# Will this change to a Trainium2 kernel pass its check?

The kernel runs 3 model parts in a row (starcoder3, gmlpb, pe) on the 8 cores of one Trainium2 chip. It is written with Tile and Bass and kept as a source tree under src/, which a build step joins into one file. The check builds it, runs it in the instruction-level simulator with the race detector on, and compares the outputs with a reference. The source before the change passes.

## The change

~~~diff
--- a/src/gmlpb/layer.py
+++ b/src/gmlpb/layer.py
@@ -51,7 +51,7 @@
     pairs = [(m[f"gm_recv{b}{t}"][:], m[f"gm_part{t}"][:]) for t in range(TILES)]
     for some in (pairs[:2], pairs[2:3], pairs[3:]):
         meet.scatter_rows(*some)
-    k.rest.fill("gm_parts")
+    k.rest.fill(f"gm_parts{b}")
 def run(k):
     m = k.mem
     rows_ = lambda t: m["sc_y0" if t < TILES else "sc_y0_last"][16 * t : 16 * t + 16, :]
--- a/src/schedule.py
+++ b/src/schedule.py
@@ -16,8 +16,8 @@
     k.sends = Stream(k, "pool", k.pool, 0)
     with k.tc.manual_schedule():
         program(k)
-GAPS = {"low0": 1, "low1": 1, "gm_norm": 2, "gm_h": 3, "gm_stats00": 1, "gm_stats01": 1, "gm_stats1": 2, "gm_parts": 3}
-GAPS |= {"pe_norm": 1, "pe_h": 2}
+GAPS = {"low0": 1, "low1": 1, "gm_norm": 2, "gm_h": 3, "gm_stats00": 1, "gm_stats01": 1, "gm_stats1": 2}
+GAPS |= {"gm_parts0": 3, "gm_parts1": 2, "pe_norm": 2, "pe_h": 2}
 def program(k):
     k.rest = Rest(k, GAPS)
     setup.identity(k)
~~~

## Review

The diff renames the fill label gm_parts to gm_parts0 and gm_parts1, lowers the second from 3 to 2 and raises pe_norm from 1 to 2. Where is GAPS consumed, and which lines of src/ call rest.fill or name these labels?

~~~text
$ grep -rnE '\.fill\(|GAPS|class Rest|k\.rest|gm_parts|pe_norm|Rest\(' src
src/starcoder3/layer.py:115:        k.rest.fill("low0")
src/starcoder3/layer.py:118:        k.rest.fill("low1")
src/starcoder3/rest.py:8:class Rest:
src/pe/layer.py:26:    outs = [m["pe_h0"][:], m["pe_h1"][:], y1.all[:], *k.rest.buffers(range(2, 4))]
src/pe/layer.py:29:        k.rest.fill("pe_norm")
src/pe/layer.py:33:        k.rest.send(meet, range(2, 4))
src/pe/layer.py:35:    k.rest.fill("pe_h")
src/pe/layer.py:37:    k.rest.sums(5)
src/pe/layer.py:43:    high = [k.rest.output(range(2))] + [k.rest.output(range(t, t + 1)) for t in range(2, 5)]
src/pe/layer.py:44:    outs = recv + [m["pe_h20"][:], m["pe_h21"][:], *(one.all[:] for one in high), *k.rest.buffers(range(4, 5))]
src/pe/layer.py:46:        k.rest.send(meet, range(4, 5))
src/pe/layer.py:48:        attend.run(k, k.rest.pieces(3))
src/pe/layer.py:50:        k.rest.sums(2)
src/schedule.py:19:GAPS = {"low0": 1, "low1": 1, "gm_norm": 2, "gm_h": 3, "gm_stats00": 1, "gm_stats01": 1, "gm_stats1": 2, "gm_parts": 3}
src/schedule.py:20:GAPS |= {"pe_norm": 1, "pe_h": 2}
src/schedule.py:22:    k.rest = Rest(k, GAPS)
src/gmlpb/layer.py:24:    k.rest.fill("gm_norm")
src/gmlpb/layer.py:30:    k.rest.fill("gm_h")
src/gmlpb/layer.py:42:        k.rest.fill("gm_stats1")
src/gmlpb/layer.py:46:            k.rest.fill(f"gm_stats0{half}")
src/gmlpb/layer.py:54:    k.rest.fill("gm_parts")
src/gmlpb/layer.py:59:    outs = buffers(k, 0) + buffers(k, 1) + k.rest.buffers(range(2)) + [low.all[:]]
src/gmlpb/layer.py:64:        block(k, 1, lambda: m["gm_x"][:], meet, lambda: k.rest.send(meet, range(2)))
~~~

The grep showed GAPS passed to Rest at src/schedule.py line 22, the class at src/starcoder3/rest.py line 8, and fill calls in gmlpb, pe and starcoder3 layers. What does fill do with a label's number, and what do send, buffers, sums and output read from its progress?

~~~text
$ cat -n src/starcoder3/rest.py | sed -n '1,75p'
1	from src.common.arena import BANKS
2	from src.common.order import Ring, section
3	from src.common.parts import Parts
4	from src.common.root import Output
5	from src.starcoder3 import down
6	from src.starcoder3.config import A, B, COLS, TILES
7	PIECES = COLS - 1
8	class Rest:
9	    def __init__(self, k, gaps):
10	        self.k, self.gaps, self.made, self.sent, self.summed, self.turn = k, gaps, 0, 0, 0, 0
11	    def fill(self, gap):
12	        k, groups = self.k, range(self.made, min(self.made + self.gaps[gap], PIECES * TILES))
13	        if not groups:
14	            return
15	        self.turn += 1
16	        with section(k, f"sc_rest{self.turn}"):
17	            parts = Parts(k, Ring(BANKS["rest"]), ("act",))
18	            for g in groups:
19	                down.group(k, parts, g // PIECES, 1 + g % PIECES)
20	            parts.banks.over(k)
21	        self.made = groups.stop
22	    def buffers(self, tiles):
23	        return [self.k.mem[f"sc_high_recv{t}"][:] for t in tiles]
24	    def send(self, meet, tiles):
25	        assert tiles.stop * PIECES <= self.made
26	        down.send(self.k, meet, "high", tiles)
27	        self.sent = tiles.stop
28	    def sums(self, n):
29	        k, steps = self.k, range(self.summed, self.summed + n)
30	        assert self.sent >= (A.n if steps.stop <= PIECES else TILES)
31	        with section(k, f"sc_sums{self.summed}"):
32	            banks = Ring(BANKS["rest"])
33	            for i in steps:
34	                down.high_rows(k, (A, B)[i // PIECES], 1 + i % PIECES, banks)
35	            banks.over(k)
36	        self.summed = steps.stop
37	    def pieces(self, n):
38	        steps = range(self.summed, self.summed + n)
39	        self.summed = steps.stop
40	        return [lambda banks, i=i: down.high_rows(self.k, (A, B)[i // PIECES], 1 + i % PIECES, banks) for i in steps]
41	    def output(self, tiles):
42	        k = self.k
43	        chunk = A if tiles.start < B.first else B
44	        def rows(t):
45	            first = 16 * (t - chunk.first)
46	            return k.mem[f"sc_x1{chunk.name}"][first : first + 16, 512:]
47	        out = k.outs[0][128 * tiles.start : 128 * tiles.stop, 512:]
48	        return Output(k, f"y0_high{tiles.start}", rows, 512 * PIECES, out, tiles)
~~~

Rest.fill runs down.group for the next gaps[label] groups capped at PIECES times TILES, and Rest.send asserts on made. The gmlpb grep showed block at line 64 sending range(2) and fill in line 54. In which order do the fills and the send run per block, and what surrounds them?

~~~text
$ cat -n src/gmlpb/layer.py | sed -n '1,75p'
1	from src.common.exchange import meeting
2	from src.common.order import section
3	from src.common.root import Output
4	from src.common.setup import turn_vectors, warm
5	from src.gmlpb import features, loads, positions, rows
6	from src.gmlpb.config import ROWS, TILES
7	from src.pe import enter
8	from src.pe import layer as pe_layer
9	from src.pe.config import SCALE
10	from src.starcoder3 import down
11	def vectors(k):
12	    with section(k, "gm_vectors"):
13	        turn_vectors(k, 1, 5, scaled=[("pe_b_q", SCALE)])
14	def weights(k):
15	    for b in range(2):
16	        k.stream.send(loads.w_in(k, b) + loads.w_out(k, b) + [loads.positions(k, b)])
17	    k.stream.send(loads.late_biases(k))
18	def buffers(k, b):
19	    m = k.mem
20	    return [m[f"gm_h{b}0"][:], m[f"gm_h{b}1"][:], m[f"gm_allstats{b}"][:]] + [m[f"gm_recv{b}{t}"][:] for t in range(TILES)]
21	def block(k, b, x, meet, late):
22	    m = k.mem
23	    rows.stats(k, b, x)
24	    k.rest.fill("gm_norm")
25	    rows.turn(k, b, x)
26	    for half in range(2):
27	        meet.gather(m[f"gm_h{b}{half}"][:], m[f"gm_h_own{half}"][:], "R q b t -> S q b R t")
28	    rows.add_bias(k, b, x)
29	    positions.constants(k, b)
30	    k.rest.fill("gm_h")
31	    features.gates(k, b)
32	    stats, all_ = m["gm_stats"][:].rearrange("p t s -> p (t s)"), m[f"gm_allstats{b}"][:]
33	    meet.gather(all_.rearrange("p c t s -> p c (t s)"), stats, "R p f -> S p R f")
34	    if b:
35	        late()
36	    features.values(k, b)
37	    if b == 0:
38	        down.last_low_rows(k, 3)
39	        late()
40	    if b:
41	        enter.tables(k)
42	        k.rest.fill("gm_stats1")
43	    else:
44	        for half in range(2):
45	            positions.transpose(k, 1, half)
46	            k.rest.fill(f"gm_stats0{half}")
47	    warm(k, 2, f"mix{b}", bank=3)
48	    features.normalize(k, b)
49	    features.mix(k, b)
50	    features.output(k, b)
51	    pairs = [(m[f"gm_recv{b}{t}"][:], m[f"gm_part{t}"][:]) for t in range(TILES)]
52	    for some in (pairs[:2], pairs[2:3], pairs[3:]):
53	        meet.scatter_rows(*some)
54	    k.rest.fill("gm_parts")
55	def run(k):
56	    m = k.mem
57	    rows_ = lambda t: m["sc_y0" if t < TILES else "sc_y0_last"][16 * t : 16 * t + 16, :]
58	    low = Output(k, "y0_low", rows_, 512, k.outs[0][:, 0:512], range(TILES + 1))
59	    outs = buffers(k, 0) + buffers(k, 1) + k.rest.buffers(range(2)) + [low.all[:]]
60	    with meeting(k, outs, n=len(outs) - 3) as meet:
61	        block(k, 0, lambda: m["sc_y0"][0:ROWS, :], meet, lambda: low.send(meet))
62	        pe_layer.early_loads(k)
63	        rows.collect(k, 0, "gm_x")
64	        block(k, 1, lambda: m["gm_x"][:], meet, lambda: k.rest.send(meet, range(2)))
65	    return low
~~~

Rest.fill calls down.group and Rest.send calls down.send in src/starcoder3/down.py, as rest.py lines 19 and 26 showed. Which memory, engines and waits do group, send and high_rows use?

~~~text
$ cat -n src/starcoder3/down.py | sed -n '1,60p'
1	from src.common.collect import add_parts, picker, shifted
2	from src.common.kern import OP
3	from src.common.order import section
4	from src.starcoder3.config import A, B, CHUNKS, COLS, P, ROWS, TILES, UP_BLOCKS
5	def group(k, parts, t, j):
6	    m, chunk = k.mem, A if t < B.first else B
7	    at, cols = P * (t - chunk.first), slice(512 * j, 512 * j + 512)
8	    pairs = [(m[f"sc_hid{chunk.name}{b}"][:, at : at + P], m[f"sc_wdown{b}"][:, cols]) for b in range(UP_BLOCKS)]
9	    if j == 0:
10	        parts.group(f"sc_low_part{t}", m[f"sc_low_part{t}"][:], pairs)
11	    else:
12	        parts.group(f"sc_high_part{t}", m[f"sc_high_part{t}"][:, 512 * (j - 1) : 512 * j], pairs)
13	def send(k, meet, which, tiles):
14	    pairs = [(k.mem[f"sc_{which}_recv{t}"][:], k.mem[f"sc_{which}_part{t}"][:]) for t in tiles]
15	    for some in [[pair] for pair in pairs] if which == "low" else [pairs]:
16	        meet.scatter_rows(*some)
17	def low_rows(k, bank):
18	    m, cols, rows = k.mem, slice(0, 512), 16 * (TILES - 1)
19	    received = [m[f"sc_low_recv{t}"][:] for t in range(TILES - 1)]
20	    residual = [(shifted(k, c.rows, 16 * c.first, rows), m[f"sc_x1{c.name}"][:, cols]) for c in CHUNKS]
21	    psum, summed = add_parts(k, bank, received, rows, residual)
22	    k.DVE.wait(summed)
23	    return k.DVE.mark(k.dve.tensor_copy(m["sc_y0"][:], psum))
24	def last_low_rows(k, bank):
25	    m, first = k.mem, 16 * (TILES - 1)
26	    with section(k, "sc_low_last"):
27	        psum, w = k.bank(bank)[0:ROWS, :], shifted(k, B.rows, 16 * B.first, ROWS)
28	        k.pe.matmul(psum, picker(k, TILES - 1, ROWS), m[f"sc_low_recv{TILES - 1}"][:], start=True, stop=False)
29	        k.DVE.wait(k.PE.mark(k.pe.matmul(psum, w, m["sc_x1B"][:, 0:512], start=False, stop=True)))
30	        k.DVE.mark(k.dve.tensor_copy(m["sc_y0_last"][first:ROWS, :], psum[first:ROWS, :]))
31	def high_rows(k, chunk, j, banks):
32	    m, rows, cols, bank = k.mem, chunk.rows, slice(512 * j, 512 * j + 512), banks.take(k.PE)
33	    x1 = m[f"sc_x1{chunk.name}"]
34	    received = [m[f"sc_high_recv{t}"][:, 512 * (j - 1) : 512 * j] for t in chunk.tiles]
35	    psum, summed = add_parts(k, bank, received, rows, [])
36	    k.DVE.wait(summed)
37	    point = k.DVE.mark(k.dve.tensor_tensor(x1[:, cols], psum, x1[:, cols], OP.add))
38	    banks.free(point)
39	    return point
40	assert COLS == 6
~~~

down.group reads sc_hid and sc_wdown and writes sc_high_part; the send asserts range(2) against made. rest.py line 16 opens section sc_rest{turn}. Hazards the moved group opens: sc_wdown or sc_hid overwritten too early, the part tile, PSUM banks, and the ACT order. Where are these tiles placed and until when, and who names sc_rest?

~~~text
$ grep -rnE 'sc_wdown|sc_hid|sc_high_part|sc_high_recv|sc_rest|"rest"|^(A|B|TILES|COLS|P|UP_BLOCKS|CHUNKS).* =' src
src/starcoder3/down.py:8:    pairs = [(m[f"sc_hid{chunk.name}{b}"][:, at : at + P], m[f"sc_wdown{b}"][:, cols]) for b in range(UP_BLOCKS)]
src/starcoder3/down.py:12:        parts.group(f"sc_high_part{t}", m[f"sc_high_part{t}"][:, 512 * (j - 1) : 512 * j], pairs)
src/starcoder3/down.py:34:    received = [m[f"sc_high_recv{t}"][:, 512 * (j - 1) : 512 * j] for t in chunk.tiles]
src/starcoder3/config.py:1:P = 128
src/starcoder3/config.py:6:TILES, WINDOW_TILES = 5, 4
src/starcoder3/config.py:7:UP_BLOCKS = HIDDEN // CORES // P
src/starcoder3/config.py:8:PIECE = 6
src/starcoder3/config.py:9:PIECES = KT // PIECE
src/starcoder3/config.py:10:COLS = WIDTH // 512
src/starcoder3/config.py:19:A, B = Chunk("A", 0, 2), Chunk("B", 2, 3)
src/starcoder3/config.py:20:CHUNKS = (A, B)
src/starcoder3/layer.py:65:        parts = Parts(k, Ring(BANKS["rest"]), ("act",))
src/starcoder3/kv.py:4:PSUM, TURNED = 6, 7
src/starcoder3/plan.py:25:        at(f"sc_hidA{b}", [128, 256], BF16, places["att"] + 512 * b, ("sc_upA", "gm_1"))
src/starcoder3/plan.py:26:        at(f"sc_hidB{b}", [128, 384], BF16, places["att"] + 3072 + 768 * b, ("sc_upA", "pe_in"))
src/starcoder3/plan.py:33:        at(f"sc_high_part{t}", [128, 512 * (COLS - 1)], BF16, RB + SLOT * t + 1024, ("gm_0", "pe_in"))
src/starcoder3/plan.py:34:        at(f"sc_high_recv{t}", [128, 512 * (COLS - 1)], BF16, RD + 5120 * t, ("gm_0", "end"))
src/starcoder3/plan.py:51:        at(f"sc_wdown{b}", [128, WIDTH], BF16, base + SLOT * (b % 3), (first, "gm_1"))
src/starcoder3/rest.py:7:PIECES = COLS - 1
src/starcoder3/rest.py:16:        with section(k, f"sc_rest{self.turn}"):
src/starcoder3/rest.py:17:            parts = Parts(k, Ring(BANKS["rest"]), ("act",))
src/starcoder3/rest.py:23:        return [self.k.mem[f"sc_high_recv{t}"][:] for t in tiles]
src/starcoder3/rest.py:32:            banks = Ring(BANKS["rest"])
src/starcoder3/up.py:17:        hid = m[f"sc_hid{chunk.name}{b}"][:]
src/starcoder3/up.py:19:        k.over(done, bank, f"sc_hid{chunk.name}{b}")
src/starcoder3/loads.py:34:    return whole(k, f"sc_wdown{b}", k.ins["starcoder3_w_down"][P * b : P * b + P, :])
src/pe/config.py:1:P = 128
src/pe/config.py:8:UP_BLOCKS = HIDDEN // CORES // P
src/pe/config.py:9:COLS = WIDTH // 512
src/common/kern.py:4:BF16, F32 = mybir.dt.bfloat16, mybir.dt.float32
src/common/kern.py:6:AX = mybir.AxisListType
src/common/arena.py:5:BANKS = {
src/common/arena.py:17:    "rest": (6, 7),
src/common/rows.py:2:P, OWN = 128, 16
src/gmlpb/config.py:1:P = 128
src/gmlpb/config.py:2:POSITIONS, WIDTH, HALF, CORES = 512, 512, 1536, 8
src/gmlpb/config.py:6:BLOCKS = ((0, 128), (128, 64))
src/shards.py:1:ALL = ("core_a", "core_b", "hbm")
~~~

The grep placed sc_wdown at plan.py line 51 until gm_1, sc_hidB at line 26 and sc_high_part at line 33 until pe_in. The moved group reads sc_wdown and sc_hidB in pe_norm. What are base, SLOT and places there, and how do those lifetimes end?

~~~text
$ cat -n src/starcoder3/plan.py | sed -n '1,60p'
1	from src.common.kern import BF16, F32
2	from src.starcoder3.config import A, B, CHUNKS, COLS, HEADS, KT, P, PIECE, PIECES, ROWS, TILES, TOKENS, UP_BLOCKS, WIDTH
3	SLOT = 6144
4	RA, RB, RC, RD, RE, RF, S = 0, 31232, 61952, 92672, 129536, 147968, 166400
5	def place(k, s):
6	    at = k.mem.place
7	    weights(at)
8	    first_norm(at)
9	    for i, c in enumerate(CHUNKS):
10	        at(f"sc_x1{c.name}", [c.rows, WIDTH], BF16, s + 6144 * i, ("start", "end"))
11	    s += 12288
12	    at("sc_bias_kv", [4, P], BF16, s, ("start", "sc_kv"))
13	    places = {"bias0": s, "att": s + 4096, "mix": s + 16640, "h2own": s + 20480, "end": s + 24320}
14	    attention(at, places)
15	    for g in range(PIECES):
16	        at(f"sc_h2A_own{g}", [128, PIECE, A.rows], BF16, places["bias0"] + 2048 + 384 * g, ("sc_collectA", "sc_upA"))
17	        own = (places["h2own"] + 2560, places["end"] + 3200)[g // 2] + 576 * (g % 2)
18	        at(f"sc_h2B_own{g}", [128, PIECE, B.rows], BF16, own, ("sc_collectA", "sc_upA"))
19	        at(f"sc_h2A{g}", [128, 8, PIECE, A.rows], BF16, RA + 3200 * g, ("sc_collectA", "sc_upA"))
20	        at(f"sc_h2B{g}", [128, 8, PIECE, B.rows], BF16, RA + 12800 + 4608 * g, ("sc_collectA", "sc_upB"))
21	        at(f"sc_n2A{g}", [A.rows, P * PIECE], BF16, RB + 1536 * g, ("sc_collectA", "sc_collectA"))
22	        at(f"sc_n2B{g}", [B.rows, P * PIECE], BF16, RB + SLOT + 1536 * g, ("sc_collectA", "sc_upA"))
23	    at("sc_temp2", [128, PIECE * B.rows], F32, places["att"] + 11392, ("sc_collectA", "sc_upA"))
24	    for b in range(UP_BLOCKS):
25	        at(f"sc_hidA{b}", [128, 256], BF16, places["att"] + 512 * b, ("sc_upA", "gm_1"))
26	        at(f"sc_hidB{b}", [128, 384], BF16, places["att"] + 3072 + 768 * b, ("sc_upA", "pe_in"))
27	    for t in range(TILES):
28	        part = ("sc_collectA" if t == 4 else "sc_att", "sc_att" if t < 2 else "sc_collectA")
29	        at(f"sc_part{t}", [128, WIDTH], BF16, RB + SLOT * t, part)
30	        at(f"sc_recv{t}", [128, WIDTH], BF16, RC + SLOT * t, ("sc_att", "sc_collectA"))
31	        at(f"sc_low_part{t}", [128, 512], BF16, RB + SLOT * t, ("sc_upB", "gm_0"))
32	        at(f"sc_low_recv{t}", [128, 512], BF16, RC + SLOT * t, ("sc_upA", "gm_0"))
33	        at(f"sc_high_part{t}", [128, 512 * (COLS - 1)], BF16, RB + SLOT * t + 1024, ("gm_0", "pe_in"))
34	        at(f"sc_high_recv{t}", [128, 512 * (COLS - 1)], BF16, RD + 5120 * t, ("gm_0", "end"))
35	    at("sc_affine", [128, 4, KT], F32, places["end"] + 2560, ("start", "sc_upA"))
36	    at("vec_rows1", [128, 128], BF16, places["end"] + 2944, ("start", "sc_upA"))
37	    at("sc_affine_raw", [4 * PIECES, P * PIECE], BF16, RC + 4 * SLOT + 1280, ("start", "sc_ln1"))
38	    at("sc_y0", [16 * (TILES - 1), 512], BF16, places["end"], ("gm_0", "end"))
39	    at("sc_y0_last", [ROWS, 512], BF16, places["mix"] + 2560, ("gm_0", "gm_1"))
40	    return places
41	def weights(at):
42	    for g in range(4):
43	        at(f"sc_wk{g}", [128, 6, 256], BF16, RB + SLOT * g, ("start", "sc_kv"))
44	        at(f"sc_wv{g}", [128, 6, 256], BF16, RB + SLOT * g + 3072, ("start", "sc_kv"))
45	        at(f"sc_wq{g}", [128, 6, 384], BF16, RE + 4608 * g, ("start", "sc_q"))
46	        at(f"sc_wup{g}", [128, 6, 768], BF16, RD + 9216 * g, ("start", "sc_upB"))
47	    for h in range(HEADS):
48	        at(f"sc_wo{h}", [128, WIDTH], BF16, RF + SLOT * h, ("start", "sc_collectA"))
49	    for b in range(UP_BLOCKS):
50	        base, first = (RE, "sc_att") if b < 3 else (RF, "sc_upA")
51	        at(f"sc_wdown{b}", [128, WIDTH], BF16, base + SLOT * (b % 3), (first, "gm_1"))
52	def first_norm(at):
53	    at("sc_x_0", [ROWS, WIDTH // 2], BF16, RC, ("start", "sc_ln1"))
54	    at("sc_x_1", [ROWS, WIDTH // 2], BF16, RB + 4 * SLOT, ("start", "sc_ln1"))
55	    at("sc_temp1", [128, PIECE * B.rows], F32, RC + 4 * SLOT + 3072, ("start", "sc_ln1"))
56	    at("sc_n", [ROWS, WIDTH], BF16, RC + SLOT, ("start", "sc_ln1"))
57	    own = RC + 2 * SLOT
58	    for g in range(PIECES):
59	        at(f"sc_h1A_own{g}", [128, PIECE, A.rows], BF16, own + 384 * g, ("start", "sc_kv"))
60	        at(f"sc_h1B_own{g}", [128, PIECE, B.rows], BF16, own + 1536 + 576 * g, ("start", "sc_kv"))
~~~

The first grep placed the pe_norm fill at src/pe/layer.py line 29 and sends of sc_high_part at lines 33 and 46. What runs before and after the pe_norm fill, which loads or writes stand near it, and what does early_loads (gmlpb/layer.py line 62) start?

~~~text
$ cat -n src/pe/layer.py | sed -n '1,60p'
1	from src.common.exchange import meeting
2	from src.common.kern import ACT
3	from src.common.order import Ring, section
4	from src.common.parts import Parts
5	from src.common.root import LastOutput, Output
6	from src.common.setup import idle, table, warm
7	from src.gmlpb import rows
8	from src.pe import attend, enter, loads, mlp, owned, qkv
9	from src.pe.config import COLS, TILES
10	def early_loads(k):
11	    k.stream.send([loads.tables(k), loads.w_qkv(k), loads.weights(k, "o")])
12	def late_loads(k):
13	    k.stream.send([loads.repeated(k, "pe_scales", ("ls_a", "ls_m")), loads.repeated(k, "pe_bias", ("b_o", "b_down"))])
14	    k.stream.send([loads.weights(k, "down"), loads.weights(k, "up")])
15	def send_parts(k, meet, pieces):
16	    for t, j in pieces:
17	        meet.scatter_rows((k.mem[f"pe_recv{t}{j}"][:], k.mem[f"pe_part{t}{j}"][:]))
18	def gather(k, meet, name):
19	    for half in range(2):
20	        meet.gather_turned(k.mem[f"{name}{half}"][:], k.mem[f"{name}_own{half}"])
21	def run(k, before):
22	    m = k.mem
23	    y1 = Output(k, "y1", lambda t: m["gm_y"][16 * t : 16 * t + 16, :], 512, k.outs[1][:, :], range(4))
24	    halves = [m[f"pe_out{j}"] for j in range(COLS)]
25	    y2 = LastOutput(k, halves, lambda t, cols: m[f"pe_y{cols.start // 512}"][16 * t : 16 * t + 16, :], k.outs[2], range(TILES))
26	    outs = [m["pe_h0"][:], m["pe_h1"][:], y1.all[:], *k.rest.buffers(range(2, 4))]
27	    with meeting(k, outs, n=len(outs) - 1, refills=False) as meet:
28	        rows.collect(k, 1, "gm_y")
29	        k.rest.fill("pe_norm")
30	        enter.stats(k)
31	        enter.norm(k)
32	        gather(k, meet, "pe_h")
33	        k.rest.send(meet, range(2, 4))
34	        y1.send(meet)
35	    k.rest.fill("pe_h")
36	    late_loads(k)
37	    k.rest.sums(5)
38	    for one in (*before, y1):
39	        one.write()
40	    qkv.run(k)
41	    table(k, ACT.Exp)
42	    recv = [m[f"pe_recv{t}{j}"][:] for t in range(TILES) for j in range(COLS)]
43	    high = [k.rest.output(range(2))] + [k.rest.output(range(t, t + 1)) for t in range(2, 5)]
44	    outs = recv + [m["pe_h20"][:], m["pe_h21"][:], *(one.all[:] for one in high), *k.rest.buffers(range(4, 5))]
45	    with meeting(k, outs, refills=False) as meet:
46	        k.rest.send(meet, range(4, 5))
47	        high[0].send(meet)
48	        attend.run(k, k.rest.pieces(3))
49	        send_parts(k, meet, [(t, j) for t in range(TILES) for j in range(COLS)])
50	        k.rest.sums(2)
51	        k.sends.hold([f"pe_recv{TILES - 1}{COLS - 1}"])
52	        high[1].send(meet)
53	        high[0].write()
54	        owned.base(k, 0, lambda cols: m["gm_y"][0:48, :])
55	        warm(k, 6, "pe_parts")
56	        with section(k, "pe_mid"):
57	            sums, turns, spare = Ring([0, 1]), Ring([2, 3]), Ring([4])
58	            owned.collect_attention(k, sums)
59	            idle(k, 8, spare)
60	            owned.norm(k, turns)
~~~

The lifetimes in plan.py name phases gm_1 and pe_in, and a group run in pe_norm lies beyond gm_1 if those phases are strict. Which pe and gmlpb tiles are placed with at( from the gm_1 or pe_in phase, and what orders a new tile after the old readers?

~~~text
$ grep -rnE 'pe_in"|"gm_1"|def at|PHASES|def over|SLOT\b.*=|^R[A-Z] *=|^R[A-Z],' src
src/starcoder3/layer.py:47:def attention(k):
src/starcoder3/q.py:51:    def over(self):
src/starcoder3/plan.py:3:SLOT = 6144
src/starcoder3/plan.py:4:RA, RB, RC, RD, RE, RF, S = 0, 31232, 61952, 92672, 129536, 147968, 166400
src/starcoder3/plan.py:25:        at(f"sc_hidA{b}", [128, 256], BF16, places["att"] + 512 * b, ("sc_upA", "gm_1"))
src/starcoder3/plan.py:26:        at(f"sc_hidB{b}", [128, 384], BF16, places["att"] + 3072 + 768 * b, ("sc_upA", "pe_in"))
src/starcoder3/plan.py:33:        at(f"sc_high_part{t}", [128, 512 * (COLS - 1)], BF16, RB + SLOT * t + 1024, ("gm_0", "pe_in"))
src/starcoder3/plan.py:39:    at("sc_y0_last", [ROWS, 512], BF16, places["mix"] + 2560, ("gm_0", "gm_1"))
src/starcoder3/plan.py:51:        at(f"sc_wdown{b}", [128, WIDTH], BF16, base + SLOT * (b % 3), (first, "gm_1"))
src/starcoder3/plan.py:68:def attention(at, places):
src/pe/plan.py:6:    at("pe_wqkv", [128, KT, 384], BF16, RC, ("gm_1", "pe_in"))
src/pe/plan.py:7:    at("pe_wo", [128, 1, WIDTH], BF16, RC + 2 * SLOT, ("gm_1", "pe_att"))
src/pe/plan.py:8:    at("pe_wup", [128, KT, 512], BF16, RE + 8192, ("pe_in", "pe_mlp"))
src/pe/plan.py:9:    at("pe_wdown", [128, UP_BLOCKS, WIDTH], BF16, RF, ("pe_in", "pe_mlp"))
src/pe/plan.py:12:    at("pe_rot_raw", [128, 2, TILES, 32], BF16, RC + 2 * SLOT + 4096, ("gm_1", "pe_in"))
src/pe/plan.py:13:    at("pe_rot_wide", [128, 2, TILES, 128], BF16, RC + 2 * SLOT + 4480, ("gm_1", "pe_in"))
src/pe/plan.py:14:    at("pe_cos", [128, TOKENS], BF16, RC + 4 * SLOT, ("gm_1", "pe_in"))
src/pe/plan.py:15:    at("pe_sin", [128, TOKENS], BF16, RC + 4 * SLOT + 1024, ("gm_1", "pe_in"))
src/pe/plan.py:16:    at("pe_n", [ROWS, 512], BF16, places["h2own"], ("pe_in", "pe_in"))
src/pe/plan.py:18:        at(f"pe_h_own{i}", [128, HALF, ROWS], BF16, places["h2own"] + 1024 + 384 * i, ("pe_in", "pe_in"))
src/pe/plan.py:20:        at(f"pe_h{i}", [128, 8, HALF, ROWS], BF16, RA + 3072 * i, ("pe_in", "pe_in"))
src/pe/plan.py:22:    at("pe_q", [128, TOKENS], BF16, s, ("pe_in", "pe_att"))
src/pe/plan.py:23:    at("pe_k", [128, TOKENS], BF16, s + 768, ("pe_in", "pe_att"))
src/pe/plan.py:24:    at("pe_v", [128, TILES, 128], BF16, s + 1536, ("pe_in", "pe_att"))
src/pe/plan.py:26:        at(f"pe_raw{i}", [128, TOKENS], BF16, s + 7680 + 768 * i, ("pe_in", "pe_in"))
src/pe/plan.py:31:        at(f"pe_turn{i}", [128, TOKENS], BF16, turn, ("pe_in", "pe_in"))
src/pe/enter.py:12:    with section(k, "pe_in"):
src/common/kern.py:41:    def over(self, points, *names):
src/common/order.py:28:    def over(self, k):
src/common/attention.py:59:    def over(self, mix):
src/common/exchange.py:32:    def over(self):
src/gmlpb/plan.py:18:        at(f"gm_bg{b}", [1, OWN], BF16, end + 1024 + 384 * b, ("start", "gm_1"))
src/gmlpb/plan.py:19:        at(f"gm_bo{b}", [ROWS, 512], BF16, places["bias0"] + 1024 * b, ("sc_upA", "gm_1"))
src/gmlpb/plan.py:20:        at(f"gm_wperm{b}", [128, TILES, 512], BF16, RB + SLOT * (0 if b == 0 else 2) + 1024, ("sc_upA", "sc_upB"))
src/gmlpb/plan.py:21:        at(f"gm_bp{b}", [P, 512], BF16, small + 2048 + 1024 * b, ("sc_upA", "gm_1"))
src/gmlpb/plan.py:24:        at(f"gm_h0{half}", [128, KT // 2, 8, ROWS], BF16, low + 2048 * half, ("gm_0", "gm_1"))
src/gmlpb/plan.py:25:        at(f"gm_h1{half}", [128, KT // 2, 8, ROWS], BF16, RD + 25600 + 2048 * half, ("gm_0", "gm_1"))
src/gmlpb/plan.py:26:        at(f"gm_h_own{half}", [128, KT // 2, ROWS], BF16, high + 3072 + 256 * half, ("gm_0", "gm_1"))
src/gmlpb/plan.py:27:    at("gm_v", [128, TILES, OWN], BF16, low + 4096, ("gm_0", "gm_1"))
src/gmlpb/plan.py:29:        at(f"gm_n{half}", [128, 2, OWN], BF16, low + 5632 + 768 * half, ("gm_0", "gm_1"))
(53 lines in all)
~~~

pe/layer.py showed late_loads at line 36 after the pe_h fill; pe/plan.py line 8 puts pe_wup at RE + 8192, inside sc_wdown1 by plan.py lines 49 to 51. Those lines did not show what orders a new tile after old readers. Does kern.py, with over at line 41, hold that rule?

~~~text
$ cat -n src/common/kern.py | sed -n '1,80p'
1	from concourse import mybir
2	from src.common.arena import Arena
3	from src.common.order import Line
4	BF16, F32 = mybir.dt.bfloat16, mybir.dt.float32
5	OP, ACT = mybir.AluOpType, mybir.ActivationFunctionType
6	AX = mybir.AxisListType
7	CORES = 8
8	EVERYONE = [list(range(CORES))]
9	class Engine:
10	    def __init__(self, k, engine, line):
11	        self.k, self.engine, self.line = k, engine, line
12	    def __getattr__(self, name):
13	        method = getattr(self.engine, name)
14	        def call(*args, **kwargs):
15	            for operand in (*args, *kwargs.values()):
16	                if hasattr(operand, "tensor"):
17	                    self.k.users.setdefault(operand.tensor.name, set()).add(self.line)
18	            return method(*args, **kwargs)
19	        return call
20	class Kern:
21	    def __init__(self, tc, ins, outs):
22	        self.tc, self.nc, self.ins, self.outs = tc, tc.nc, ins, outs
23	        nc = tc.nc
24	        self.pid = nc.sync.partition_id()
25	        self.section_id, self.touched, self.listed, self.users = 0, None, None, {}
26	        self.mem = Arena(nc, self.touch)
27	        self.banks = [nc.alloc_psum_tensor(f"bank{i}", [128, 512], F32) for i in range(8)]
28	        engines = (("pe", nc.tensor), ("act", nc.scalar), ("dve", nc.vector), ("pool", nc.gpsimd))
29	        self.lines = [Line(self, engine, name + "_line") for name, engine in engines]
30	        self.PE, self.ACT, self.DVE, self.POOL = self.lines
31	        self.pe, self.act, self.dve, self.pool = (Engine(self, line.engine, line) for line in self.lines)
32	        self.sp = nc.sync
33	    def touch(self, name, tensor):
34	        if self.touched is not None:
35	            self.touched[name] = tensor
36	    def ends(self, tensor):
37	        lines = self.users.get(tensor[:].tensor.name, ())
38	        if not lines or any(not line.count for line in lines):
39	            lines = self.lines
40	        return [(line, line.count) for line in lines if line.count]
41	    def over(self, points, *names):
42	        points = points if isinstance(points, list) else [points]
43	        if all(point[2] == self.section_id for point in points):
44	            for name in names:
45	                self.listed[name] = points
46	    def affine(self, name, tiles):
47	        i = ("g_a", "b_a", "g_m", "b_m").index(name)
48	        return self.mem["sc_affine"][:, i, tiles.start : tiles.stop]
49	    def bank(self, i):
50	        self.touch(i, self.banks[i])
51	        return self.banks[i][:]
52	    def bank16(self, i):
53	        return self.bank(i).bitcast(BF16)
~~~

kern.py did not show the wait; it records users per tensor, touched names per section and points listed by over (lines 17 and 33 to 45), from the Line class in src/common/order.py. How does section there turn touched names into waits, and how do Ring and its over treat two banks where one was used?

~~~text
$ cat -n src/common/order.py | sed -n '1,80p'
1	from contextlib import contextmanager
2	class Line:
3	    def __init__(self, k, engine, name):
4	        self.k, self.engine, self.count = k, engine, 0
5	        self.sem = k.tc.alloc_semaphore(name)
6	    def mark(self, instruction):
7	        instruction.then_inc(self.sem, 1)
8	        self.count += 1
9	        return self, self.count, self.k.section_id
10	    def wait(self, *points):
11	        for point in points:
12	            if isinstance(point, list):
13	                self.wait(*point)
14	            elif point and point[2] == self.k.section_id:
15	                self.engine.wait_ge(point[0].sem, point[1])
16	    def wait_own(self):
17	        self.engine.wait_ge(self.sem, self.count)
18	class Ring:
19	    def __init__(self, buffers):
20	        self.buffers, self.credit, self.turn, self.at = list(buffers), [None] * len(buffers), 0, 0
21	    def take(self, writer):
22	        self.at = self.turn % len(self.buffers)
23	        self.turn += 1
24	        writer.wait(self.credit[self.at])
25	        return self.buffers[self.at]
26	    def free(self, points, at=None):
27	        self.credit[self.at if at is None else at] = points
28	    def over(self, k):
29	        for name, points in zip(self.buffers, self.credit):
30	            if points:
31	                k.over(points, name)
32	@contextmanager
33	def section(k, name):
34	    k.section_id += 1
35	    for line in k.lines:
36	        line.count = 0
37	    k.touched, k.listed, k.users, done = {}, {}, {}, {}
38	    with k.tc.tile_critical(name=name, done=done):
39	        yield
40	        unnamed = set(k.users) - {tensor[:].tensor.name for tensor in k.touched.values()}
41	        assert not unnamed, f"{unnamed} not named in the section: Tile would wait for everything"
42	        for name, tensor in k.touched.items():
43	            points = k.listed.get(name) or k.ends(tensor)
44	            for point in points:
45	                done.setdefault((point[0].sem, point[1]), []).append(tensor[:])
46	        for line in k.lines:
47	            if line.count:
48	                done.setdefault((line.sem, line.count), [])
49	    k.touched = k.listed = None
~~~

order.py showed that section hands Tile, per touched tensor, the points listed by over or else the final counts that k.ends gives, and that Ring.over lists the credit of each bank that has one. pe_norm now takes two banks. How does Arena place tensors that share bytes, and which sections share banks 6 and 7 of BANKS?

~~~text
$ cat -n src/common/arena.py | sed -n '1,70p'
1	import math
2	from concourse import mybir
3	from src.stages import WHEN
4	SLAB = 207 * 1024
5	BANKS = {
6	    "scores": (0, 1),
7	    "turned": (2, 3),
8	    "mixed": 4,
9	    "beside": (5, 6, 7),
10	    "first_norm": (0, 1, 2, 3),
11	    "queries": (2, 3, 4, 5, 6, 7),
12	    "turn_a": (1, 2, 3),
13	    "hidden": (0, 1, 2, 3, 4, 5),
14	    "sums_b": (6, 7),
15	    "turn_b": (0, 1, 6, 7),
16	    "low": (4, 5, 6),
17	    "rest": (6, 7),
18	}
19	class Placed:
20	    def __init__(self, name, handle, touch):
21	        self.name, self.handle, self.touch, self.shape = name, handle, touch, handle.shape
22	    def __getitem__(self, key):
23	        self.touch(self.name, self.handle)
24	        return self.handle[key]
25	class Arena:
26	    def __init__(self, nc, touch):
27	        self.nc, self.touch = nc, touch
28	        self.base = -(-nc.sbuf_base // 32) * 32
29	        nc.alloc_sbuf_tensor("arena", [128, SLAB], mybir.dt.uint8)
30	        self.placed, self.tensors = [], {}
31	    def place(self, name, shape, dtype, offset, life):
32	        size, life = math.prod(shape[1:]) * mybir.dt.size(dtype), (WHEN[life[0]], WHEN[life[1]])
33	        assert offset % 32 == 0 and offset + size <= SLAB, (name, offset, size)
34	        for other, at, length, lives in self.placed:
35	            apart = at + length <= offset or offset + size <= at or lives[1] < life[0] or life[1] < lives[0]
36	            assert apart, f"{name} {offset, size, life} meets {other} {at, length, lives}"
37	        self.placed.append((name, offset, size, life))
38	        handle = self.nc.alloc_sbuf_tensor_at(name, list(shape), dtype, offset=self.base + offset)
39	        self.tensors[name] = Placed(name, handle, self.touch)
40	    def __getitem__(self, name):
41	        return self.tensors[name]
~~~

arena.py placed tensors at asserted offsets by life, and showed banks 6 and 7 also in beside, queries, turn_b and sums_b; which sections use them beside pe_norm was not shown. How does Parts, imported by rest.py line 3, order matmul, ACT copy and bank reuse for one, two or three groups?

~~~text
$ cat -n src/common/parts.py | sed -n '1,50p'
1	class Parts:
2	    def __init__(self, k, banks, engines=("act", "dve")):
3	        self.k, self.banks, self.turn, self.last = k, banks, 0, {}
4	        self.evacuate_by(engines)
5	    def evacuate_by(self, engines):
6	        k = self.k
7	        lines = {"act": (k.ACT, k.act.copy), "dve": (k.DVE, k.dve.tensor_copy)}
8	        self.engines = [lines[name] for name in engines]
9	    def group(self, name, out, pairs, ready=None):
10	        k = self.k
11	        bank = self.banks.take(k.PE)
12	        each = ready if isinstance(ready, list) else [ready] + [None] * len(pairs)
13	        psum = k.bank(bank)[0 : out.shape[0], :]
14	        for i, (w, m) in enumerate(pairs):
15	            k.PE.wait(each[i])
16	            product = k.pe.matmul(psum, w, m, start=i == 0, stop=i == len(pairs) - 1)
17	        product = k.PE.mark(product)
18	        line, copy = self.engines[self.turn % len(self.engines)]
19	        self.turn += 1
20	        line.wait(product)
21	        done = line.mark(copy(out, psum))
22	        self.banks.free(done)
23	        self.last.setdefault(name, {})[line] = done
24	        k.over(list(self.last[name].values()), name)
25	        return done
~~~

parts.py showed that each group marks its last matmul on PE, ACT waits for that mark before copying, and take makes PE wait for the copy before reusing a bank. Does the check agree that the change passes?

## Verdict

1. The change: the fills in program order give 12 groups by the end of block 0 (low0 and low1 in src/starcoder3/layer.py 1+1, block 0 2+3+1+1+3), then 2+3+2 in block 1. Old parts, pe_norm and pe_h add 3+1+2, new ones 2+2+2: 25 both times. Only group 21 (tile 4, j=2) moves, from gm_parts1 to pe_norm.
2. Sends (rest.py 25): range(2) needs 10 and has 17; range(2,4) needs 20 and has 23; range(4,5) needs 25 and has 25. Every sent group is made.
3. Overwrite of sc_wdown: pe_wup starts at RE+8192, inside sc_wdown1 (RE+6144 to RE+12288). late_loads (pe/layer.py 36) stands after the pe_h fill, which still runs groups 23 and 24 on the same sc_wdown tensors. The moved read comes later on PE. The section reports each touched tensor to Tile with the points listed by over, else with its users' final counts (order.py 42-45); a group lists no points for sc_wdown (parts.py 24).
4. sc_hidB and sc_high_part4 are placed until pe_in; offsets are unchanged, and pe_h used both later already.
5. PSUM: pe_norm now takes banks 6 and 7. PE waits for the ACT copy before reuse (parts.py 11, 20-22); Ring.over reports both banks to Tile.
6. Semaphores: PE and ACT reach 2 instead of 1 in pe_norm; points carry a section id, and wait skips those of other sections. How Tile takes the counts from one section to the next was not read: open, likely sound, since the sections and their order stay.
7. The heaviest risk, step 3, likely comes out ordered: passes.

Forecast: passes.

## The check

~~~text
tile_stack_starcoder3_gmlpb_pe.py: 50 modules, 2011 lines
Relative error of output 0 in the simulator: 5.286e-03
Relative error of output 1 in the simulator: 7.853e-03
Relative error of output 2 in the simulator: 8.353e-03
1 passed
~~~

## What the pass rests on

The check answered that the changed kernel passes. The heaviest risk was pe_wup over sc_wdown, with late_loads in pe/layer.py lines 35 and 36 behind the pe_h fill. Where is the stream's send defined, and which sizes do KT, UP_BLOCKS and WIDTH give?

~~~text
$ grep -rnE 'class Stream|stream\.|Stream\(|late_loads|^(KT|UP_BLOCKS|WIDTH|HIDDEN|CORES|P|HALF)\b.*=|WIDTH, .*=' src
src/starcoder3/config.py:1:P = 128
src/starcoder3/config.py:2:TOKENS, WIDTH, HIDDEN, CORES = 640, 3072, 6144, 8
src/starcoder3/config.py:5:KT = WIDTH // P
src/starcoder3/config.py:7:UP_BLOCKS = HIDDEN // CORES // P
src/starcoder3/layer.py:17:    k.stream.send(loads.rows(k))
src/starcoder3/layer.py:18:    k.side_stream.send([loads.affine(k)])
src/starcoder3/layer.py:19:    k.stream.send([load for g in range(4) for load in loads.w_kv(k, g)], max_dma_last_dim=1536)
src/starcoder3/layer.py:20:    k.stream.send([loads.w_q(k, g) for g in range(4)], max_dma_last_dim=2304)
src/starcoder3/layer.py:24:    k.stream.send([(name, dmas)] + gm_loads.biases(k))
src/starcoder3/layer.py:33:        k.side_stream.send([loads.bias_kv(k), loads.vectors(k), loads.rotation(k)])
src/starcoder3/layer.py:41:    k.stream.hold([f"sc_h1B{PIECES - 1}"])
src/starcoder3/layer.py:42:    k.stream.send([loads.w_o(k, h) for h in range(3)] + loads.residual(k))
src/starcoder3/layer.py:43:    k.stream.send([loads.w_up(k, g) for g in range(2)])
src/starcoder3/layer.py:57:        k.stream.hold(["sc_recv1"])
src/starcoder3/layer.py:58:        k.stream.send([loads.w_up(k, g) for g in range(2, 4)] + [loads.w_down(k, 0)])
src/starcoder3/layer.py:85:    k.stream.hold(["sc_recv4"])
src/starcoder3/layer.py:86:    k.stream.send([loads.w_down(k, b) for b in range(1, UP_BLOCKS)])
src/starcoder3/layer.py:87:    k.stream.hold([f"sc_h2B{PIECES - 1}"])
src/pe/config.py:1:P = 128
src/pe/config.py:2:TOKENS, WIDTH, HIDDEN, CORES = 384, 1024, 4096, 8
src/pe/config.py:3:KT, TILES = WIDTH // P, TOKENS // P
src/pe/config.py:4:HALF = KT // 2
src/pe/config.py:8:UP_BLOCKS = HIDDEN // CORES // P
src/pe/layer.py:11:    k.stream.send([loads.tables(k), loads.w_qkv(k), loads.weights(k, "o")])
src/pe/layer.py:12:def late_loads(k):
src/pe/layer.py:13:    k.stream.send([loads.repeated(k, "pe_scales", ("ls_a", "ls_m")), loads.repeated(k, "pe_bias", ("b_o", "b_down"))])
src/pe/layer.py:14:    k.stream.send([loads.weights(k, "down"), loads.weights(k, "up")])
src/pe/layer.py:36:    late_loads(k)
src/schedule.py:15:    k.stream, k.side_stream = Stream(k, "sp", k.sp, 8), Stream(k, "act", k.act, 3)
src/schedule.py:16:    k.sends = Stream(k, "pool", k.pool, 0)
src/common/kern.py:7:CORES = 8
src/common/stream.py:1:class Stream:
src/common/rows.py:2:P, OWN = 128, 16
src/gmlpb/config.py:1:P = 128
src/gmlpb/config.py:2:POSITIONS, WIDTH, HALF, CORES = 512, 512, 1536, 8
src/gmlpb/config.py:4:KT = WIDTH // P
src/gmlpb/layer.py:16:        k.stream.send(loads.w_in(k, b) + loads.w_out(k, b) + [loads.positions(k, b)])
src/gmlpb/layer.py:17:    k.stream.send(loads.late_biases(k))
~~~

The grep put Stream in src/common/stream.py line 1, and pe/config.py gives KT 1024/128 = 8 and HIDDEN/CORES/P = 4, so pe_wup spans 8 x 512 x 2 = 8192 bytes from RE + 8192. Does Stream.send issue the load at once?

~~~text
$ cat -n src/common/stream.py | sed -n '1,50p'
1	class Stream:
2	    def __init__(self, k, name, engine, depth):
3	        self.k, self.name, self.engine, self.turn = k, name, engine, 0
4	        self.held = k.tc.alloc_semaphore(f"{name}_held")
5	        self.ring = [k.tc.alloc_semaphore(f"{name}{i}") for i in range(depth)]
6	    def hold(self, names):
7	        done = {}
8	        with self.k.tc.tile_critical(name=f"{self.name}_hold{self.turn}", done=done):
9	            tensors = [self.k.mem[x][:] for x in names]
10	            self.engine.keepalive_nop([self.engine.lower_ap(x) for x in tensors])
11	            self.engine.nop().then_inc(self.held, 1)
12	            done[(self.held, 1)] = tensors
13	    def send(self, loads, **how):
14	        assert len(loads) <= len(self.ring)
15	        done = {}
16	        with self.k.tc.tile_critical(name=f"{self.name}_{self.turn}", done=done):
17	            for name, dmas, *sources in loads:
18	                sem = self.ring[self.turn % len(self.ring)]
19	                self.turn += 1
20	                for out, in_ in dmas:
21	                    self.engine.dma_start(out=out, in_=in_, **how).then_inc(sem, 16)
22	                done[(sem, 16 * len(dmas))] = [self.k.mem[x][:] for x in (name, *sources)]
~~~

stream.py lines 13 to 22 showed that send starts its DMAs inside a tile_critical at the point of the program where it is called. With the same section mechanism, this order in pe/layer.py decides who owns the bytes at RE + 8192. What does the check print when late_loads stands before the pe_h fill?

The order in pe/layer.py lines 35 and 36 keeps late_loads behind the last groups. pe_wup fills 8 x 512 x 2 = 8192 bytes from RE + 8192, which covers columns 1024 to 3071 of sc_wdown1 (RE + 6144 to RE + 12288). Groups 23 and 24 read columns 2048 to 3071 there in pe_h. The change's counts still finish all 25 groups before these loads. With the loads first, those groups should read bytes last written through pe_wup.

~~~diff
--- a/src/pe/layer.py
+++ b/src/pe/layer.py
@@ -32,8 +32,8 @@
         gather(k, meet, "pe_h")
         k.rest.send(meet, range(2, 4))
         y1.send(meet)
+    late_loads(k)
     k.rest.fill("pe_h")
-    late_loads(k)
     k.rest.sums(5)
     for one in (*before, y1):
         one.write()
~~~

The build likely succeeds and the run likely stops with a bad read: a matmul of the pe_h fill reads sc_wdown1 or another sc_wdown tensor, whose bytes were last written through pe_wup or pe_wdown.

~~~text
tile_stack_starcoder3_gmlpb_pe.py: 50 modules, 2011 lines
E   concourse.bass_interp.WorkerFailure: Worker process crashed during simulation: 1 (exit code 1), 2 (exit code 1), 3 (exit code 1), 4 (exit code 1), 5 (exit code 1), 6 (exit code 1), 7 (exit code 1), 8 (exit code 1)
E   Worker 1 raised RuntimeError: Attempt to read data for sbuf tensor timed_kernel/sc_wdown1_135 (id: 46) accessed memory that's potentially conflicting with
E     - timed_kernel/pe_wup_318 (debug: Some(OpDebugInfo(OpDebugInfoData { op_name: None, tensorizer_id: None, filename: Some("tile_stack_starcoder3_gmlpb_pe.py"), lineno: Some(45), bass_funcname: Some("common_arena__Arena.place"), kernel_name: Some("test_tile_stack_starcoder3_gmlpb_pe:timed_kernel"), 
E    [len(self.mem_ids) = 281]
E   caused by RuntimeError: in instruction I-4628: OpDebugInfo(OpDebugInfoData { op_name: None, tensorizer_id: None, filename: Some("tile_stack_starcoder3_gmlpb_pe.py"), lineno: Some(117), bass_funcname: Some("common_kern__Engine.__getattr__.<locals>.call"), kernel_name: Some("test_tile_stack_starcoder3_gmlpb_pe:timed_kernel"), 
E   (The other workers' errors are in this exception's `raised`, and on stderr.)
1 failed
~~~

## Why

The change moves one group, number 21 counted from 0 (tile 4, j=2), from the gm_parts fill of block 1 to the pe_norm fill in src/pe/layer.py. All 25 groups are still made by the end of the pe_h fill, and each Rest.send finds the groups its assert demands. late_loads, which loads pe_wup over part of the bytes of sc_wdown1, still stands behind that fill. The changed kernel passed. With late_loads ahead of the pe_h fill, worker 1 reported a read of sc_wdown1 potentially conflicting with pe_wup. That run bears out the order for groups 23 and 24; it does not isolate the moved group, the new counts or the second bank in pe_norm.

Read before the verdict: src/starcoder3/rest.py:1-75, src/gmlpb/layer.py:1-75, src/starcoder3/down.py:1-60, src/starcoder3/plan.py:1-60, src/pe/layer.py:1-60, src/common/kern.py:1-80, src/common/order.py:1-80, src/common/arena.py:1-70, src/common/parts.py:1-50.
